# Will this change to a Trainium2 kernel pass its check?

The kernel runs 3 model parts in a row (ditl, santa, persimmon) on the 8 cores of one Trainium2 chip. It is written with Tile and Bass and kept as a source tree under src/, which a build step joins into one file. The check builds it, runs it in the instruction-level simulator with the race detector on, and compares the outputs with a reference. The source before the change passes.

## The change

~~~diff
--- a/src/ditl/attention.py
+++ b/src/ditl/attention.py
@@ -9,13 +9,6 @@
     lo, free = 64 * h, 64 - 64 * h
     queries = m.q[:, h, g].rearrange("p r i -> p (r i)")
     keys = m.k[:, h].rearrange("p g r i -> p (g r i)")
-    def score(i):
-        def f(pair, b):
-            q = queries[:, i * 128 : (i + 1) * 128]
-            return nc.tensor.matmul(pair[:, b, :], q, keys[:, b * 512 : (b + 1) * 512], start=True, stop=True)
-        return f
-    def maxima(i):
-        return lambda pair: (pair.rearrange("p b f -> p (b f)"), m.mw[:, index, free + i : free + i + 1])
     def key(j):
         def f(bank):
             last = nc.tensor.matmul(bank, keys[:, j * 128 : (j + 1) * 128], queries, start=True, stop=True)
@@ -47,33 +40,41 @@
         nc.scalar.wait_ge(s.pe.sem, s.pe.up(last))
         s.act.up(nc.scalar.copy(mix[:], t))
         s.free(s.act, mix)
-    return Unit([score(i) for i in range(4)], [maxima(i) for i in range(4)], turn, shift, [key(j) for j in range(8)], weigh, norm, after if h else None)
-def half(env, m, s, g):
-    nc, read = env.nc, []
-    for p in range(2):
-        pair = env.arena.bank(2 * p, 2)
-        for b in range(2):
-            q = m.q[:, 0, 0].rearrange("p r i -> p (r i)")[:, (2 * p + b) * 128 : (2 * p + b + 1) * 128]
-            last = nc.tensor.matmul(pair[:, b, :], q, m.k[:, 0, g].rearrange("p r i -> p (r i)"), start=True, stop=True)
-        nc.vector.wait_ge(s.pe.sem, s.pe.up(last))
-        read.append(s.dve.up(nc.vector.tensor_reduce(out=m.mx[:, g, 2 * p : 2 * p + 2], in_=pair, axis=AX, op=MAX, negate=True)))
-    return read
+    return Unit(turn, shift, [key(j) for j in range(8)], weigh, norm, after if h else None)
+def maxima(env, m, s, g, step, b, i):
+    nc, pair = env.nc, env.arena.bank(2 * (step % 2), 2)
+    flat = lambda t, rows, h, part: t[rows, h, part].rearrange("p r i -> p (r i)")
+    for h in range(2):
+        rows = slice(64 * h, 64 * h + 64)
+        last = nc.tensor.matmul(pair[:, h, :], flat(m.q, rows, h, g)[:, i * 128 : (i + 1) * 128], flat(m.k, rows, h, b), start=True, stop=True)
+    nc.vector.wait_ge(s.pe.sem, s.pe.up(last))
+    return s.dve.up(nc.vector.tensor_reduce(out=m.mx[:, g, b, :, i], in_=pair, axis=AX, op=MAX, negate=True))
+def combine(env, m, s, g):
+    env.nc.vector.wait_ge(s.dve.sem, s.dve.n)
+    for h in range(2):
+        out = m.mw[:, 2 * g + h, 64 - 64 * h : 68 - 64 * h]
+        n = s.dve.up(env.nc.vector.tensor_tensor(out=out, in0=m.mx[:, g, 0, h], in1=m.mx[:, g, 1, h], op=MIN))
+    return n
+def first(env, m, s, b):
+    read = [0, 0]
+    for i in range(4):
+        env.nc.tensor.wait_ge(s.dve.sem, read[i % 2])
+        read[i % 2] = maxima(env, m, s, 0, i, b, i)
+    s.free(s.pe, m.q, m.k, *env.arena.banks(0, 2))
+    s.free(s.dve, m.mx, *env.arena.banks(0, 2))
 def early(env, m):
     with section(env, "a_early", 1) as s:
-        half(env, m, s, 0)
-        s.free(s.pe, m.q, m.k, *env.arena.banks(0, 2))
-        s.free(s.dve, m.mx, *env.arena.banks(0, 2))
+        first(env, m, s, 0)
 def run(env, m):
     nc, c = env.nc, env.consts
-    def first(s):
-        read = half(env, m, s, 1)
+    def start(s):
         qkv.last(env, m, s)
-        nc.vector.wait_ge(s.dve.sem, read[1])
-        return read, s.dve.up(nc.vector.tensor_tensor(out=m.mw[:, 0, 64:68], in0=m.mx[:, 0], in1=m.mx[:, 1], op=MIN))
+        return combine(env, m, s, 0)
     with section(env, "a_attention", 1) as s:
         p = Pipeline(env, s, cfg.SCALE)
         late = {(3, 2): lambda: mod.gate(env, m, s, 0, 2, nc.vector)}
-        p.run([unit(env, m, g, h) for g in range(2) for h in range(2)], first, late, lambda bank: warm.half(env, bank))
+        scores = [lambda u=u: maxima(env, m, s, 1, u, u % 2, u // 2) for u in range(8)]
+        p.run([unit(env, m, g, h) for g in range(2) for h in range(2)], start, scores, lambda: combine(env, m, s, 1), late, lambda bank: warm.half(env, bank))
         s.free(s.pe, m.q, m.k, m.v, m.pt, m.mw, m.mixq, c.ident, c.ones, c.blocks, *env.arena.banks(0))
         s.free(s.dve, m.q, m.mw, m.mx, m.rec, m.mixq, c.blocks, *env.arena.banks(0, 2, 6, 7))
         s.free(s.act, m.pt, *env.arena.banks(4, 5), at=max(p.freed))
--- a/src/ditl/layer.py
+++ b/src/ditl/layer.py
@@ -48,7 +48,7 @@
     warm.up(env, 14, 5)
     qkv.first(env, m)
     attention.early(env, m)
-    qkv.second(env, m)
+    qkv.second(env, m, lambda s: attention.first(env, m, s, 1))
     env.stream.behind(m.xt)
     weights.mod(env, 1)
     weights.out(env)
--- a/src/ditl/pipeline.py
+++ b/src/ditl/pipeline.py
@@ -1,9 +1,9 @@
-from src.common.types import ACT, AX, BF16, MAX
+from src.common.types import ACT, BF16
 TURNED = slice(448, 512)
+SCORES = {(0, 0): 0, (0, 2): 1, (0, 4): 2, (0, 6): 3, (1, 0): 4, (1, 1): 5, (1, 3): 6, (1, 5): 7}
 class Unit:
-    def __init__(self, scores, maxima, turn, shift, keys, weigh, norm, after=None):
-        self.scores, self.maxima, self.turn, self.shift = scores, maxima, turn, shift
-        self.keys, self.weigh, self.norm, self.after = keys, weigh, norm, after
+    def __init__(self, turn, shift, keys, weigh, norm, after=None):
+        self.turn, self.shift, self.keys, self.weigh, self.norm, self.after = turn, shift, keys, weigh, norm, after
 class Pipeline:
     def __init__(self, env, s, scale):
         self.env, self.nc, self.s, self.scale = env, env.nc, s, scale
@@ -12,21 +12,9 @@
         self.late = None
     def out(self, k):
         return self.env.arena.bank(6 + k % 2)
-    def score(self, units, k, step):
-        if k >= len(units):
-            return
-        nc, s, unit, i = self.nc, self.s, units[k], step // 2
-        pair = self.env.arena.bank(2 * (i % 2), 2)
-        if step % 2 == 0:
-            nc.tensor.wait_ge(s.dve.sem, self.read[i % 2])
-        last = unit.scores[i](pair, step % 2)
-        if step % 2:
-            nc.vector.wait_ge(s.pe.sem, s.pe.up(last))
-            src, dst = unit.maxima[i](pair)
-            self.read[i % 2] = self.maxed = s.dve.up(nc.vector.tensor_reduce(out=dst, in_=src, axis=AX, op=MAX, negate=True))
     def turn(self, unit, k):
         nc, s, t = self.nc, self.s, self.out(k)[:, TURNED].bitcast(BF16)
-        nc.tensor.wait_ge(s.dve.sem, self.maxed)
+        nc.tensor.wait_ge(s.dve.sem, self.maxed[k // 2])
         nc.tensor.wait_ge(s.act.sem, self.copied)
         nc.vector.wait_ge(s.pe.sem, s.pe.up(unit.turn(t)))
         self.ready = s.dve.up(unit.shift(t))
@@ -38,12 +26,10 @@
             nc.vector.wait_ge(s.pe.sem, s.pe.up(last))
             unit.norm(s, self.out(k))
             self.late = (unit, self.out(k), s.dve.n) if unit.after else None
-    def run(self, units, first, steps, idle):
+    def run(self, units, start, scores, combine, steps, idle):
         nc, s = self.nc, self.s
-        self.read, self.maxed = first(s)
+        self.maxed = [start(s), None]
         self.turn(units[0], 0)
-        for step in range(2):
-            self.score(units, 1, step)
         before, normed = None, [0, 0]
         for k, unit in enumerate(units):
             if k:
@@ -62,14 +48,19 @@
                     nc.tensor.wait_ge(s.act.sem, self.copied)
                     idle(6 + (k + 1) % 2)
                     self.turn(units[k + 1], k + 1)
-                self.score(units, k + 1 + (j > 5), (j + 2) % 8)
+                if (k, j) in SCORES:
+                    step = SCORES[k, j]
+                    nc.tensor.wait_ge(s.dve.sem, self.read[step % 2])
+                    self.read[step % 2] = scores[step]()
+                    if step == 7:
+                        self.maxed[1] = combine()
                 if before:
                     self.weigh(units, *before)
                     normed[before[0] % 2] = s.dve.n if before[1] == 7 else normed[before[0] % 2]
                 before = (k, j, self.freed[b])
                 if (k, j) in steps:
                     steps[k, j]()
-                elif k + 1 == len(units):
+                elif k > 1:
                     idle(0)
                 if j == 2 and self.late:
                     late, bank, count = self.late
--- a/src/ditl/plan.py
+++ b/src/ditl/plan.py
@@ -35,7 +35,7 @@
     "mw": ([128, 4, 128], BF16, A + 54 * KB + 256),
     "mixq": ([128, 8, 128], BF16, A + 55 * KB + 256),
     "rec": ([128, 4, 4], F32, A + 57 * KB + 256),
-    "mx": ([128, 2, 4], F32, A + 57 * KB + 320),
+    "mx": ([128, 2, 2, 2, 4], F32, A + 57 * KB + 320),
     "mix0": ([128, 512], BF16, A + 58 * KB),
     "mix1": ([128, 512], BF16, A + 59 * KB),
     **{f"mixes{g}": ([128, 8, 64], BF16, A + (60 + g) * KB) for g in range(2)},
--- a/src/ditl/qkv.py
+++ b/src/ditl/qkv.py
@@ -8,7 +8,6 @@
 def prepare(env, m):
     nc = env.nc
     for h, lo in ((0, 64), (1, 0)):
-        nc.vector.memset(m.q[lo : lo + 64, h], 0.0)
         nc.vector.memset(m.k[lo : lo + 64, h], 1.0)
     nc.vector.memset(m.mw[:], 0.0)
 def fold(env, m, which):
@@ -58,10 +57,12 @@
                 s.act.up(nc.scalar.activation(out, src, ACT.Identity, bias=bias))
         for up in {nc.vector: s.dve, nc.scalar: s.act}[engines[0]], {nc.vector: s.dve, nc.scalar: s.act}[engines[1]]:
             s.free(up, (m.q, m.k)[i], *self.env.arena.banks(b))
-    def values(self, b):
+    def values(self, b, between=None):
         nc, m, s, c, ps = self.nc, self.m, self.s, self.env.consts, self.env.arena.bank(b)
         nc.tensor.matmul(ps.rearrange("p (j f) -> p j f", j=4), c.ones[0:1, :], m.vrow[:].unsqueeze(1).broadcast_to([1, 4, 128]), start=True, stop=False, skip_group_check=True)
         for j in range(4):
+            if j == 2 and between:
+                between(s)
             for k in range(8):
                 for r in range(2):
                     last = nc.tensor.matmul(ps[64 * r : 64 * r + 64, 128 * j : 128 * j + 128], self.xs[:, 2 * j + r, k, :], m.wf[:, V, k, :], start=False, stop=k == 7, skip_group_check=True)
@@ -80,12 +81,12 @@
         half.turned(Q, 1, (nc.vector, nc.scalar))
         half.values(4)
         free(env, m, s, m.xs0, (0, 4))
-def second(env, m):
+def second(env, m, between):
     nc = env.nc
     with section(env, "a_qkv1", 0) as s:
         half = Half(env, m, s, 1)
-        half.turned(K, 5, (nc.vector, nc.scalar))
-        half.values(6)
+        half.turned(K, 5, (nc.scalar, nc.scalar))
+        half.values(6, between)
         free(env, m, s, m.xs1, (5, 6))
 def last(env, m, s):
     half = Half(env, m, s, 1)
~~~

## Review

The diff adds a call to attention.first inside the qkv.second section and removes the memset of m.q in prepare. Who writes, frees and guards m.q and m.k, and which engines do so in src/ditl/qkv.py?

~~~text
$ cat -n src/ditl/qkv.py | sed -n '1,80p'
1	from src.common.section import section
2	from src.common.types import ACT, ADD, MUL
3	from src.ditl import mod
4	Q, K, V = range(3)
5	def load(env, m):
6	    for i, n in enumerate("qkv"):
7	        env.nc.sync.dma_start(out=m.b3[:, i, :], in_=env.ins[f"ditl_b_{n}"][:].unsqueeze(0))
8	def prepare(env, m):
9	    nc = env.nc
10	    for h, lo in ((0, 64), (1, 0)):
11	        nc.vector.memset(m.q[lo : lo + 64, h], 0.0)
12	        nc.vector.memset(m.k[lo : lo + 64, h], 1.0)
13	    nc.vector.memset(m.mw[:], 0.0)
14	def fold(env, m, which):
15	    nc, a, c, w = env.nc, env.arena, env.consts, env.stream.get("a_qkv")
16	    with section(env, "a_fold", which) as s:
17	        ps = a.bank(6)
18	        mod.first_columns(env, m, s, ps)
19	        ready = s.dve.n
20	        nc.scalar.wait_ge(s.dve.sem, ready)
21	        for k in range(8):
22	            scale = m.cols[:, k : k + 1]
23	            if k < 5:
24	                nc.vector.wait_ge(s.dve.sem, ready)
25	                s.dve.up(nc.vector.tensor_scalar(out=m.wf[:, :, k, :], in0=w[:, :, k, :], scalar1=scale, scalar2=None, op0=MUL))
26	            else:
27	                s.act.up(nc.scalar.activation(m.wf[:, :, k, :], w[:, :, k, :], ACT.Copy, scale=scale))
28	        nc.tensor.wait_ge(s.dve.sem, ready)
29	        for i in (Q, K):
30	            col = ps[:, 16 + i : 17 + i]
31	            for k in range(8):
32	                nc.tensor.matmul(col, w[:, i, k, :], m.sh[:, k : k + 1], start=k == 0, stop=False)
33	            nc.tensor.matmul(col, m.b3[0:1, i, :], c.ones[0:1, 0:1], start=False, stop=True)
34	        row = ps[0:1, 128:256]
35	        for k in range(8):
36	            nc.tensor.matmul(row, m.sh[:, k : k + 1], w[:, V, k, :], start=k == 0, stop=False)
37	        nc.vector.wait_ge(s.pe.sem, s.pe.up(nc.tensor.matmul(row, c.ones[0:1, 0:1], m.b3[0:1, V, :], start=False, stop=True)))
38	        s.dve.up(nc.vector.tensor_copy(m.qkb[:], ps[:, 16:18]))
39	        s.dve.up(nc.vector.tensor_copy(m.vrow[:], row))
40	        s.free(s.pe, w, m.z0, m.sh, m.b3, c.ones, *a.banks(6))
41	        s.free(s.dve, w, m.sh, m.cols, m.bm1, m.wf, m.qkb, m.vrow, *a.banks(6))
42	        s.free(s.act, w, m.cols, m.wf)
43	class Half:
44	    def __init__(self, env, m, s, g):
45	        self.env, self.m, self.s, self.g, self.nc, self.xs = env, m, s, g, env.nc, (m.xs0, m.xs1)[g]
46	    def turned(self, i, b, engines):
47	        nc, m, s, ps = self.nc, self.m, self.s, self.env.arena.bank(b)
48	        for k in range(8):
49	            last = nc.tensor.matmul(ps, m.wf[:, i, k, :], self.xs[:, :, k, :], start=k == 0, stop=k == 7)
50	        n = s.pe.up(last)
51	        for h, eng in enumerate(engines):
52	            rows = slice(64 * h, 64 * h + 64)
53	            out, src, bias = (m.q, m.k)[i][rows, h, self.g].rearrange("p r i -> p (r i)"), ps[rows], m.qkb[rows, i : i + 1]
54	            eng.wait_ge(s.pe.sem, n)
55	            if eng is nc.vector:
56	                s.dve.up(nc.vector.tensor_scalar_add(out, src, bias))
57	            else:
58	                s.act.up(nc.scalar.activation(out, src, ACT.Identity, bias=bias))
59	        for up in {nc.vector: s.dve, nc.scalar: s.act}[engines[0]], {nc.vector: s.dve, nc.scalar: s.act}[engines[1]]:
60	            s.free(up, (m.q, m.k)[i], *self.env.arena.banks(b))
61	    def values(self, b):
62	        nc, m, s, c, ps = self.nc, self.m, self.s, self.env.consts, self.env.arena.bank(b)
63	        nc.tensor.matmul(ps.rearrange("p (j f) -> p j f", j=4), c.ones[0:1, :], m.vrow[:].unsqueeze(1).broadcast_to([1, 4, 128]), start=True, stop=False, skip_group_check=True)
64	        for j in range(4):
65	            for k in range(8):
66	                for r in range(2):
67	                    last = nc.tensor.matmul(ps[64 * r : 64 * r + 64, 128 * j : 128 * j + 128], self.xs[:, 2 * j + r, k, :], m.wf[:, V, k, :], start=False, stop=k == 7, skip_group_check=True)
68	        nc.scalar.wait_ge(s.pe.sem, s.pe.up(last))
69	        s.act.up(nc.scalar.copy(m.v[:, 4 * self.g : 4 * self.g + 4, :, 0:64], ps.rearrange("p (j h f) -> p j h f", j=4, h=2)))
70	        s.free(s.act, m.v, *self.env.arena.banks(b))
71	def free(env, m, s, xs, banks):
72	    s.free(s.pe, m.wf, xs, m.vrow, env.consts.ones, *env.arena.banks(*banks))
73	    s.free(s.dve, m.qkb)
74	    s.free(s.act, m.qkb)
75	def first(env, m):
76	    nc = env.nc
77	    with section(env, "a_qkv0", 0) as s:
78	        half = Half(env, m, s, 0)
79	        half.turned(K, 0, (nc.vector, nc.scalar))
80	        half.turned(Q, 1, (nc.vector, nc.scalar))
~~~

Lines 50-60 of src/ditl/qkv.py show that the producers of K write m.k with an increment on s.dve or s.act, and lines 61-67 show values() waiting for neither before its matmuls. The inserted attention.first reads m.k of half 1, so this is a first open hazard. The diff also drops the memset of line 11 for the 64 rows of m.q per head (64 to 127 for head 0, 0 to 63 for head 1). How do turn, shift and key in src/ditl/attention.py use m.q and m.mw?

~~~text
$ cat -n src/ditl/attention.py | sed -n '1,80p'
1	from src.ditl.pipeline import Pipeline, Unit
2	from src.common import warm
3	from src.common.section import section
4	from src.common.types import AX, BF16, MAX, MIN, MUL
5	from src.ditl import config as cfg
6	from src.ditl import mod, qkv
7	def unit(env, m, g, h):
8	    nc, c, index = env.nc, env.consts, 2 * g + h
9	    lo, free = 64 * h, 64 - 64 * h
10	    queries = m.q[:, h, g].rearrange("p r i -> p (r i)")
11	    keys = m.k[:, h].rearrange("p g r i -> p (g r i)")
12	    def score(i):
13	        def f(pair, b):
14	            q = queries[:, i * 128 : (i + 1) * 128]
15	            return nc.tensor.matmul(pair[:, b, :], q, keys[:, b * 512 : (b + 1) * 512], start=True, stop=True)
16	        return f
17	    def maxima(i):
18	        return lambda pair: (pair.rearrange("p b f -> p (b f)"), m.mw[:, index, free + i : free + i + 1])
19	    def key(j):
20	        def f(bank):
21	            last = nc.tensor.matmul(bank, keys[:, j * 128 : (j + 1) * 128], queries, start=True, stop=True)
22	            return last, bank, m.pt[:, index % 2, j, :]
23	        return f
24	    def turn(t):
25	        return nc.tensor.transpose(t, m.mw[:, index, :], c.ident[:])
26	    def shift(t):
27	        out = queries[free : free + 64].rearrange("p (b f) -> p b f", b=4)
28	        src = t[free : free + 64].unsqueeze(1).broadcast_to([64, 4, 128])
29	        return nc.vector.tensor_tensor(out=out, in0=src, in1=c.blocks[free : free + 64], op=MUL)
30	    def weigh(j, bank):
31	        for i in range(4):
32	            last = nc.tensor.matmul(bank[:, 65 * i : 65 * i + 65], m.pt[:, index % 2, j, i * 128 : (i + 1) * 128], m.v[:, j, h, :],
33	                                    start=j == 0 and i == 0, stop=j == 7, skip_group_check=True)
34	        return last
35	    def norm(s, bank):
36	        out = bank[:, 0:260].rearrange("p (t f) -> p t f", t=4)
37	        rec = m.rec[:, index, :]
38	        n = s.dve.up(nc.vector.reciprocal(rec, out[:, :, 64]))
39	        nc.vector.wait_ge(s.dve.sem, n)
40	        s.dve.up(nc.vector.tensor_tensor(out=m.mixq[:, 4 * g : 4 * g + 4, lo : lo + 64], in0=out[:, :, 0:64],
41	                                         in1=rec.unsqueeze(2).broadcast_to([128, 4, 64]), op=MUL))
42	    def after(s, bank, n):
43	        t, mix = bank.bitcast(BF16)[:, 0:512], (m.mix0, m.mix1)[g]
44	        nc.tensor.wait_ge(s.dve.sem, n)
45	        for i in range(4):
46	            last = nc.tensor.transpose(t[:, i * 128 : (i + 1) * 128], m.mixq[:, 4 * g + i, :], c.ident[:])
47	        nc.scalar.wait_ge(s.pe.sem, s.pe.up(last))
48	        s.act.up(nc.scalar.copy(mix[:], t))
49	        s.free(s.act, mix)
50	    return Unit([score(i) for i in range(4)], [maxima(i) for i in range(4)], turn, shift, [key(j) for j in range(8)], weigh, norm, after if h else None)
51	def half(env, m, s, g):
52	    nc, read = env.nc, []
53	    for p in range(2):
54	        pair = env.arena.bank(2 * p, 2)
55	        for b in range(2):
56	            q = m.q[:, 0, 0].rearrange("p r i -> p (r i)")[:, (2 * p + b) * 128 : (2 * p + b + 1) * 128]
57	            last = nc.tensor.matmul(pair[:, b, :], q, m.k[:, 0, g].rearrange("p r i -> p (r i)"), start=True, stop=True)
58	        nc.vector.wait_ge(s.pe.sem, s.pe.up(last))
59	        read.append(s.dve.up(nc.vector.tensor_reduce(out=m.mx[:, g, 2 * p : 2 * p + 2], in_=pair, axis=AX, op=MAX, negate=True)))
60	    return read
61	def early(env, m):
62	    with section(env, "a_early", 1) as s:
63	        half(env, m, s, 0)
64	        s.free(s.pe, m.q, m.k, *env.arena.banks(0, 2))
65	        s.free(s.dve, m.mx, *env.arena.banks(0, 2))
66	def run(env, m):
67	    nc, c = env.nc, env.consts
68	    def first(s):
69	        read = half(env, m, s, 1)
70	        qkv.last(env, m, s)
71	        nc.vector.wait_ge(s.dve.sem, read[1])
72	        return read, s.dve.up(nc.vector.tensor_tensor(out=m.mw[:, 0, 64:68], in0=m.mx[:, 0], in1=m.mx[:, 1], op=MIN))
73	    with section(env, "a_attention", 1) as s:
74	        p = Pipeline(env, s, cfg.SCALE)
75	        late = {(3, 2): lambda: mod.gate(env, m, s, 0, 2, nc.vector)}
76	        p.run([unit(env, m, g, h) for g in range(2) for h in range(2)], first, late, lambda bank: warm.half(env, bank))
77	        s.free(s.pe, m.q, m.k, m.v, m.pt, m.mw, m.mixq, c.ident, c.ones, c.blocks, *env.arena.banks(0))
78	        s.free(s.dve, m.q, m.mw, m.mx, m.rec, m.mixq, c.blocks, *env.arena.banks(0, 2, 6, 7))
79	        s.free(s.act, m.pt, *env.arena.banks(4, 5), at=max(p.freed))
80	        s.free(s.act, *env.arena.banks(6, 7))
~~~

The hazard on m.k in the changed a_qkv1 section depends on what section() orders by itself. Where is section defined, and which places enter one?

~~~text
$ grep -rnE 'def section|with section|class .*(Section|Sem|Counter)' src
src/ditl/mod.py:63:    with section(env, "a_mod1", 2) as s:
src/ditl/ln.py:8:    with section(env, "a_ln1") as s:
src/ditl/ln.py:27:    with section(env, "a_split", 2) as s:
src/ditl/attention.py:62:    with section(env, "a_early", 1) as s:
src/ditl/attention.py:73:    with section(env, "a_attention", 1) as s:
src/ditl/ffn.py:13:    with section(env, f"a_up{partner}{g}", which) as s:
src/ditl/ffn.py:39:    with section(env, "a_downp", 1) as s:
src/ditl/ffn.py:54:    with section(env, f"a_down{g}", which) as s:
src/ditl/qkv.py:16:    with section(env, "a_fold", which) as s:
src/ditl/qkv.py:77:    with section(env, "a_qkv0", 0) as s:
src/ditl/qkv.py:85:    with section(env, "a_qkv1", 0) as s:
src/ditl/out.py:41:    with section(env, "a_out0", 0) as s:
src/ditl/out.py:48:    with section(env, "a_columns1", 2) as s:
src/ditl/out.py:51:    with section(env, "a_level0", 1) as s:
src/ditl/out.py:62:    with section(env, "a_out1", 2) as s:
src/common/warm.py:16:    with section(env, "warm", which) as s:
src/common/section.py:10:class Section:
src/common/section.py:18:def section(env, name, which=0):
src/santa/layer.py:28:        with section(env, "b_level0", 1) as s:
src/santa/layer.py:33:        with section(env, "b_turn0", 1) as s:
src/santa/layer.py:62:        with section(env, "b_ln2", 0) as s:
src/santa/layer.py:87:        with section(env, "b_ln2b", 1) as s:
src/santa/layer.py:92:        with section(env, "b_ln2c", 1) as s:
src/santa/layer.py:107:    with section(env, f"b_sum{g}{nbs[0]}", which) as s:
src/santa/layer.py:190:    with section(env, f"b_last{b}", b % 2) as s:
src/santa/fold.py:29:    with section(env, "b_fold", 1) as s:
src/santa/fold.py:41:    with section(env, "b_bias", 0) as s:
src/santa/attention.py:70:    with section(env, "b_attention") as s:
src/santa/ffn.py:18:    with section(env, "b_up1", 0) as s:
src/santa/ffn.py:37:    with section(env, f"b_up{g}{part}", part % 2) as s:
src/santa/ffn.py:57:    with section(env, f"b_down{g}{nb}", i % 2) as s:
src/santa/qkv.py:6:    with section(env, "b_kv", 1) as s:
src/santa/qkv.py:29:    with section(env, "b_q1") as s:
src/santa/qkv.py:37:    with section(env, "b_order", 2) as s:
src/santa/out.py:37:    with section(env, "b_out", which) as s:
src/santa/out.py:62:    with section(env, "b_x1", which) as s:
src/santa/out.py:66:    with section(env, "b_bd", 0) as s:
src/persimmon/rotate.py:11:    with section(env, "c_rotate") as s:
src/persimmon/out.py:9:    with section(env, "c_out") as s:
src/persimmon/keys.py:6:    with section(env, "c_keys", which) as s:
~~~

Lines 26-29 of src/ditl/attention.py show shift() filling the 64 free rows of m.q over 4 blocks of 128 columns. Many sections exist; the class is at src/common/section.py:10. What do entering, counting and freeing in it order?

~~~text
$ cat -n src/common/section.py | sed -n '1,60p'
1	from contextlib import contextmanager
2	ENGINES = ("pe", "act", "dve", "pool", "sp")
3	class Count:
4	    def __init__(self, sem):
5	        self.sem, self.n = sem, 0
6	    def up(self, inst, by=1):
7	        inst.then_inc(self.sem, by)
8	        self.n += by
9	        return self.n
10	class Section:
11	    def __init__(self, sems, done):
12	        self.done = done
13	        for name, sem in zip(ENGINES, sems):
14	            setattr(self, name, Count(sem))
15	    def free(self, count, *tensors, at=None):
16	        self.done.setdefault((count.sem, count.n if at is None else at), []).extend(t[:] for t in tensors)
17	@contextmanager
18	def section(env, name, which=0):
19	    done = {}
20	    s = Section(env.sems[which], done)
21	    with env.tc.tile_critical(name=name, done=done):
22	        yield s
23	        for e in ENGINES:
24	            c = getattr(s, e)
25	            if c.n:
26	                done.setdefault((c.sem, c.n), [])
~~~

The diff removes the assignment of self.read from run() and still indexes self.read[step % 2]. Where is read initialised in src/ditl/pipeline.py, and what stands ahead of each score, turn and key matmul on the tensor engine?

~~~text
$ cat -n src/ditl/pipeline.py | sed -n '1,80p'
1	from src.common.types import ACT, AX, BF16, MAX
2	TURNED = slice(448, 512)
3	class Unit:
4	    def __init__(self, scores, maxima, turn, shift, keys, weigh, norm, after=None):
5	        self.scores, self.maxima, self.turn, self.shift = scores, maxima, turn, shift
6	        self.keys, self.weigh, self.norm, self.after = keys, weigh, norm, after
7	class Pipeline:
8	    def __init__(self, env, s, scale):
9	        self.env, self.nc, self.s, self.scale = env, env.nc, s, scale
10	        self.read, self.freed = [0, 0], [0, 0]
11	        self.tiles = self.copied = 0
12	        self.late = None
13	    def out(self, k):
14	        return self.env.arena.bank(6 + k % 2)
15	    def score(self, units, k, step):
16	        if k >= len(units):
17	            return
18	        nc, s, unit, i = self.nc, self.s, units[k], step // 2
19	        pair = self.env.arena.bank(2 * (i % 2), 2)
20	        if step % 2 == 0:
21	            nc.tensor.wait_ge(s.dve.sem, self.read[i % 2])
22	        last = unit.scores[i](pair, step % 2)
23	        if step % 2:
24	            nc.vector.wait_ge(s.pe.sem, s.pe.up(last))
25	            src, dst = unit.maxima[i](pair)
26	            self.read[i % 2] = self.maxed = s.dve.up(nc.vector.tensor_reduce(out=dst, in_=src, axis=AX, op=MAX, negate=True))
27	    def turn(self, unit, k):
28	        nc, s, t = self.nc, self.s, self.out(k)[:, TURNED].bitcast(BF16)
29	        nc.tensor.wait_ge(s.dve.sem, self.maxed)
30	        nc.tensor.wait_ge(s.act.sem, self.copied)
31	        nc.vector.wait_ge(s.pe.sem, s.pe.up(unit.turn(t)))
32	        self.ready = s.dve.up(unit.shift(t))
33	    def weigh(self, units, k, j, n):
34	        nc, s, unit = self.nc, self.s, units[k]
35	        nc.tensor.wait_ge(s.act.sem, n)
36	        last = unit.weigh(j, self.out(k))
37	        if j == 7:
38	            nc.vector.wait_ge(s.pe.sem, s.pe.up(last))
39	            unit.norm(s, self.out(k))
40	            self.late = (unit, self.out(k), s.dve.n) if unit.after else None
41	    def run(self, units, first, steps, idle):
42	        nc, s = self.nc, self.s
43	        self.read, self.maxed = first(s)
44	        self.turn(units[0], 0)
45	        for step in range(2):
46	            self.score(units, 1, step)
47	        before, normed = None, [0, 0]
48	        for k, unit in enumerate(units):
49	            if k:
50	                nc.tensor.wait_ge(s.act.sem, self.freed[self.tiles % 2])
51	                idle(4 + self.tiles % 2)
52	            nc.tensor.wait_ge(s.dve.sem, self.ready)
53	            for j in range(8):
54	                b = self.tiles % 2
55	                self.tiles += 1
56	                nc.tensor.wait_ge(s.act.sem, self.freed[b])
57	                last, src, dst = unit.keys[j](self.env.arena.bank(4 + b))
58	                nc.scalar.wait_ge(s.pe.sem, s.pe.up(last))
59	                self.freed[b] = s.act.up(nc.scalar.activation(dst, src, ACT.Exp, scale=self.scale))
60	                if j == 7 and k + 1 < len(units):
61	                    nc.tensor.wait_ge(s.dve.sem, normed[(k + 1) % 2])
62	                    nc.tensor.wait_ge(s.act.sem, self.copied)
63	                    idle(6 + (k + 1) % 2)
64	                    self.turn(units[k + 1], k + 1)
65	                self.score(units, k + 1 + (j > 5), (j + 2) % 8)
66	                if before:
67	                    self.weigh(units, *before)
68	                    normed[before[0] % 2] = s.dve.n if before[1] == 7 else normed[before[0] % 2]
69	                before = (k, j, self.freed[b])
70	                if (k, j) in steps:
71	                    steps[k, j]()
72	                elif k + 1 == len(units):
73	                    idle(0)
74	                if j == 2 and self.late:
75	                    late, bank, count = self.late
76	                    late.after(s, bank, count)
77	                    self.late, self.copied = None, s.act.n
78	        self.weigh(units, *before)
79	        for _ in range(6):
80	            idle(0)
~~~

The lines of src/ditl/qkv.py read so far end at line 80. The changed second() passes two scalar engines to turned(); what do second() and last() do with K and Q of half 1, and which waits does last() place?

~~~text
$ cat -n src/ditl/qkv.py | sed -n '80,110p'
80	        half.turned(Q, 1, (nc.vector, nc.scalar))
81	        half.values(4)
82	        free(env, m, s, m.xs0, (0, 4))
83	def second(env, m):
84	    nc = env.nc
85	    with section(env, "a_qkv1", 0) as s:
86	        half = Half(env, m, s, 1)
87	        half.turned(K, 5, (nc.vector, nc.scalar))
88	        half.values(6)
89	        free(env, m, s, m.xs1, (5, 6))
90	def last(env, m, s):
91	    half = Half(env, m, s, 1)
92	    half.turned(Q, 7, (env.nc.scalar, env.nc.scalar))
93	    s.free(s.pe, m.wf, m.xs1)
94	    s.free(s.act, m.qkb)
~~~

Two hazards stand open. Section and Count add no wait of their own; the ACT writes of K half 1 precede attention.first without a PE wait, and Q half 1 from last() (line 92) precedes step 0 at (0, 0), where freed[0] is 0. Where does a doc say what tile_critical orders inside?

~~~text
$ grep -rnE 'tile_critical|race[ _]detect|vector clock|happens.before' docs
(library or docs, not printed)
~~~

The diff grows m.mx at A + 57 * KB + 320 and drops the memset of m.q. Which lines of src/ditl place the tiles mx, rec, q and k, and do neighbours share those bytes?

~~~text
$ grep -rnE '"(q|k|mx|rec|mixq|mw|mix0|v|pt)":|57 \* KB|\bKB\b.*=|m\.mx|prepare\(|\.second\(|\.early\(' src/ditl
src/ditl/layer.py:43:    qkv.prepare(env, m)
src/ditl/layer.py:50:    attention.early(env, m)
src/ditl/layer.py:51:    qkv.second(env, m)
src/ditl/layer.py:57:    mod.second(env, m)
src/ditl/layer.py:69:    out.second(env, m)
src/ditl/plan.py:20:    "pt": ([128, 2, 8, 512], BF16, A + 12 * KB),
src/ditl/plan.py:32:    "q": ([128, 2, 2, 8, 64], BF16, A + 44 * KB),
src/ditl/plan.py:33:    "k": ([128, 2, 2, 8, 64], BF16, A + 48 * KB),
src/ditl/plan.py:34:    "v": ([128, 8, 2, 65], BF16, A + 52 * KB),
src/ditl/plan.py:35:    "mw": ([128, 4, 128], BF16, A + 54 * KB + 256),
src/ditl/plan.py:36:    "mixq": ([128, 8, 128], BF16, A + 55 * KB + 256),
src/ditl/plan.py:37:    "rec": ([128, 4, 4], F32, A + 57 * KB + 256),
src/ditl/plan.py:38:    "mx": ([128, 2, 4], F32, A + 57 * KB + 320),
src/ditl/plan.py:39:    "mix0": ([128, 512], BF16, A + 58 * KB),
src/ditl/attention.py:59:        read.append(s.dve.up(nc.vector.tensor_reduce(out=m.mx[:, g, 2 * p : 2 * p + 2], in_=pair, axis=AX, op=MAX, negate=True)))
src/ditl/attention.py:65:        s.free(s.dve, m.mx, *env.arena.banks(0, 2))
src/ditl/attention.py:72:        return read, s.dve.up(nc.vector.tensor_tensor(out=m.mw[:, 0, 64:68], in0=m.mx[:, 0], in1=m.mx[:, 1], op=MIN))
src/ditl/attention.py:78:        s.free(s.dve, m.q, m.mw, m.mx, m.rec, m.mixq, c.blocks, *env.arena.banks(0, 2, 6, 7))
src/ditl/qkv.py:8:def prepare(env, m):
~~~

The grep of docs/ pointed to docs/trainium-docs/programming-models/02-tile.md, lines 118 to 140, where a section body is raw Bass with no waits added by Tile between its instructions. src/ditl/plan.py:38-39 settles m.mx: 2*2*2*4*4 = 128 bytes from 57 KB + 320 end at 57 KB + 448, below 58 KB. What do the rules on done order in a section body?

~~~text
$ cat -n docs/trainium-docs/programming-models/02-tile.md | sed -n '114,176p'
(library or docs, not printed)
~~~

src/ditl/layer.py:43-51 calls prepare, early and second. Which calls stand around those lines?

~~~text
$ cat -n src/ditl/layer.py | sed -n '30,75p'
30	        feed_forward_half(env, cc, load_keys)
31	def attention_half(env, cc, load_next):
32	    nc, m = env.nc, env.ditl
33	    pack = start(env)
34	    load_next(env)
35	    c = consts.build(env)
36	    mod.silu(env, m)
37	    ln.first(env, m)
38	    exchange.gather(cc, 0, m.z0[:], m.part0[:], "R i f -> S R (i f)")
39	    for g, xs in enumerate((m.xs0, m.xs1)):
40	        exchange.gather(cc, 1 + g, xs[:], m.xt[:, g], "R p k i -> S p R k i")
41	    consts.build_rest(env)
42	    ln.split(env, m)
43	    qkv.prepare(env, m)
44	    qkv.fold(env, m, 1)
45	    pack.turn(nc, env.arena.bank(7), c.ident)
46	    pack.out(nc, m.bmod[:], "b_mod", "b_up")
47	    consts.build_sums(env)
48	    warm.up(env, 14, 5)
49	    qkv.first(env, m)
50	    attention.early(env, m)
51	    qkv.second(env, m)
52	    env.stream.behind(m.xt)
53	    weights.mod(env, 1)
54	    weights.out(env)
55	    weights.up(env, range(4))
56	    weights.down(env, (0, 1))
57	    mod.second(env, m)
58	    exchange.gather(cc, 3, m.z1[:], m.part1[:], "R i f -> S R (i f)")
59	    attention.run(env, m)
60	    for g, (mix, mixes) in enumerate(((m.mix0, m.mixes0), (m.mix1, m.mixes1))):
61	        exchange.scatter(cc, 4 + g, mixes[:], mix[:], "R p (S i) -> S p R i")
62	    env.stream.behind(m.mix0)
63	    weights.down(env, (2,))
64	def feed_forward_half(env, cc, load_keys):
65	    m, stream = env.ditl, env.stream
66	    out.first(env, m, lambda s: fold.gains(env, env.santa, s))
67	    stream.behind(m.mix1)
68	    santa_weights.projections(env)
69	    out.second(env, m)
70	    weights.down(env, (3,), paced=True)
71	    load_keys(env, (1,), 2)
72	    exchange.to_partner(env, cc, 6, m.h2p0[:], m.h20[:])
73	    ffn.up(env, m, 0, 0, (0, 1), 0, {12: lambda s: out.level(env, m, s, 1)})
74	    ffn.up(env, m, 1, 0, (4, 6), 1, {8: lambda s: ln.turn(env, m, s, 1)})
75	    exchange.to_partner(env, cc, 7, m.h2p1[:], m.h21[:])
~~~

The diff places idle(0) from k = 2 on, writing a bank that maxima also reads. What does warm.half do, and does it carry a wait or an increment that could order PE behind ACT?

~~~text
$ grep -rnE 'def (half|up|bank|banks)\b|wait_ge|matmul|\.up\(|return .*bank|race|sems\s*=' src/common
src/common/norm.py:3:    return s.dve.up(nc.vector.bn_stats(out=work[:, 6 * i : 6 * i + 6], in_=x))
src/common/norm.py:6:    nc.vector.wait_ge(s.dve.sem, s.dve.n)
src/common/norm.py:8:    n = s.dve.up(nc.vector.bn_aggr(out=w[:, at : at + 2], in_=w[:, :at]))
src/common/norm.py:9:    nc.vector.wait_ge(s.dve.sem, n)
src/common/norm.py:10:    n = s.dve.up(nc.vector.tensor_scalar(out=v, in0=w[:, at + 1 : at + 2], scalar1=eps, scalar2=None, op0=ADD))
src/common/norm.py:12:    nc.gpsimd.wait_ge(s.dve.sem, n)
src/common/norm.py:13:    n = s.pool.up(nc.gpsimd.tensor_tensor(out=r, in0=v, in1=minus_half[rows], op=POW))
src/common/norm.py:15:    nc.vector.wait_ge(s.pool.sem, n)
src/common/norm.py:16:    return [s.dve.up(nc.vector.tensor_scalar(out=out[:, i * 512 : (i + 1) * 512], in0=part, scalar1=w[:, at : at + 1], scalar2=r, op0=SUB, op1=MUL))
src/common/norm.py:20:    nc.vector.wait_ge(s.dve.sem, s.dve.n)
src/common/norm.py:21:    s.dve.up(nc.vector.bn_aggr(out=w[:, at : at + 2], in_=w[:, :at]))
src/common/norm.py:26:    nc.tensor.wait_ge(s.dve.sem, s.dve.n)
src/common/norm.py:27:    n = s.pe.up(nc.tensor.matmul(bank[:, 0:2], pairs[:], w[:, at : at + 2], start=True, stop=True))
src/common/norm.py:28:    nc.vector.wait_ge(s.pe.sem, n)
src/common/norm.py:29:    step = lambda inst: nc.vector.wait_ge(s.dve.sem, s.dve.up(inst))
src/common/norm.py:34:    n = s.dve.up(nc.vector.tensor_scalar(out=v, in0=whole, scalar1=eps, scalar2=None, op0=ADD))
src/common/norm.py:35:    nc.gpsimd.wait_ge(s.dve.sem, n)
src/common/norm.py:36:    n = s.pool.up(nc.gpsimd.tensor_tensor(out=r, in0=v, in1=minus_half[:], op=POW))
src/common/norm.py:38:    nc.vector.wait_ge(s.pool.sem, n)
src/common/norm.py:39:    nc.vector.wait_ge(s.act.sem, acts)
src/common/norm.py:41:        s.dve.up(nc.vector.tensor_scalar(out=out[:, i * 512 : (i + 1) * 512], in0=part, scalar1=mean, scalar2=r, op0=SUB, op1=MUL))
src/common/norm.py:46:    return [(env.arena.bank(first + 2 * (k // 8) + (k % 8 > 4)).bitcast(BF16)[:, at * 128 : (at + 1) * 128]) for k in range(n) for at in ((k % 8) % 5,)]
src/common/norm.py:50:            nc.tensor.wait_ge(s.dve.sem, ready[k // 4])
src/common/norm.py:53:            yield s.pe.up(last)
src/common/warm.py:4:    return env.nc.tensor.matmul(env.arena.bank(bank), c.ones[:], c.blocks[:].rearrange("p b f -> p (b f)"), start=True, stop=True)
src/common/warm.py:5:def half(env, bank):
src/common/warm.py:7:    return env.nc.tensor.matmul(env.arena.bank(bank)[:, 0:256], c.ones[:], c.blocks[:, 0:2].rearrange("p b f -> p (b f)"), start=True, stop=True)
src/common/warm.py:10:        env.nc.tensor.wait_ge(count.sem, count.n)
src/common/warm.py:14:def up(env, n, bank, which=0):
src/common/warm.py:19:        s.pe.up(last)
src/common/bias.py:6:    return nc.tensor.matmul(bank, ones[p, 0 : bank.shape[0]], rows[p, cols], start=True, stop=stop, skip_group_check=skip_group_check)
src/common/section.py:6:    def up(self, inst, by=1):
src/common/arena.py:23:    def bank(self, i, n=1):
src/common/arena.py:25:    def banks(self, *which):
src/common/groups.py:5:    def run(self, matmuls, *outs):
src/common/groups.py:9:            self.env.nc.tensor.wait_ge(count.sem, n)
src/common/groups.py:11:        n = self.s.pe.up(matmuls(bank))
src/common/groups.py:14:            engine.wait_ge(self.s.pe.sem, n)
src/common/groups.py:16:                count.up(inst)
src/common/groups.py:18:        return bank
(44 lines in all)
~~~

Page 02-tile.md says that in a section with done Tile orders a body instruction behind what was done before with the tensors that it touches, and adds no waits between the body's own instructions. The warm.py lines printed show a wait at line 10, but no call in the diff reaches it between K writes and maxima; warm.half (lines 5-7) shows only a matmul. layer.py:50-51 runs early, then second. Does the check report the unordered ACT write and PE read?

## Verdict

1. The change moves the maxima of the g = 0 queries over K half 1 into a_qkv1, between values() steps j = 1 and 2, and the g = 1 maxima to (0, 0) onwards.
2. Before, K half 1 was read in a_attention, after a_qkv1, so Tile ordered it through the done entries of section.py:15. Q half 1 was first scored at k = 0, j = 6, behind PE waits on ACT's freed counts (pipeline.py:56, 65).
3. Now ACT writes both heads of m.k half 1 (qkv.py:58) and PE reads them in the same section. values() holds no PE wait on ACT (qkv.py:61-67), and first() waits for s.dve at 0. The s.pe wait of ACT orders the opposite direction. Section bodies get no inner waits. This fires, and weighs most.
4. Q half 1, written by ACT in last() (qkv.py:92), is read at (0, 0): the PE waits ahead are for copied = 0, freed[0] = 0 and DVE counts, none of which covers those ACT writes. This fires too.
5. m.mx ends at 57 KB + 448, below mix0 at 58 KB (plan.py:38-39): closed.
6. The dropped memset of m.q: maxima reads rows 64h to 64h+63, written by turned(), and shift() fills the other 64 before key() (attention.py:26-29, pipeline.py:52): closed.
7. idle(0) from k = 2 follows turn's wait for maxed[1], which covers the DVE reads of bank 0: closed.
8. The row-tiled matmuls of maxima, where the increment rides on head 1, stay open and are likely harmless.

Forecast: data race.

## The check

~~~text
tile_stack_ditl_santa_persimmon.py: 50 modules, 2234 lines
E   concourse.bass_interp.WorkerRaceCondition: Worker process crashed during simulation: 1 (exit code 1), 2 (exit code 1), 3 (exit code 1), 4 (exit code 1), 5 (exit code 1), 6 (exit code 1), 7 (exit code 1), 8 (exit code 1)
E   Worker 1 raised bass_rust.RaceCondition: Single-core race (core 0)
E   READ(timed_kernel/a_k_145) without proper synchronization with prior op WRITE(timed_kernel/a_k_145) which is Activation instruction #16, but this READ is only synchronized with Activation instructions through #15.
E   Prior Instruction I-643 : ACT Activation wait:S[DMAHOSTGEN2_88]>=16 out=[dt.bfloat16@timed_kernel/a_k_145_set+512:[[2048, 64], [1, 512]]] in=[dt.float32@bank5_set:[[512, 64], [1, 512]], dt.float32@timed_kernel/a_qkb_140_set+1:[[2, 64], [1, 1]], 1, 0] func=ActivationFunctionType.Identity  update:S[act0]++1 layer=timed_kernel
E   Current Instruction I-680 :  PE Matmult wait:S[pe1]>=6 out=[dt.float32@pair0_set:[[1024, 128], [1, 512]]] in=[dt.bfloat16@timed_kernel/a_k_145_set+512:[[2048, 64], [1, 512]], dt.bfloat16@timed_kernel/a_q_144_set:[[2048, 64], [1, 128]]] start_tensor_calc=True stop_tensor_calc=True tile_size=(64, 128) tile_position=(0, 0)  layer=timed_kernel
E   Prior WRITE AP: PhysicalAccessPattern(ap=[[2048, 64], [1, 512]], offset=512, dtype=dt.bfloat16, dynamic_ap_info=None, memref='timed_kernel/a_k_145', memsetref='timed_kernel/a_k_145_set', shape_register=None, bass_ap=None)
E   Current READ AP: PhysicalAccessPattern(ap=[[2048, 64], [1, 512]], offset=512, dtype=dt.bfloat16, dynamic_ap_info=None, memref='timed_kernel/a_k_145', memsetref='timed_kernel/a_k_145_set', shape_register=None, bass_ap=None)
E   Shadow view of prior WRITE:460
E   Shadow view of current READ:460
E   Prior Instruction Traceback:
E     File "test_sim_stack_ditl_santa_persimmon.py", line 1161, in test_tile_stack_ditl_santa_persimmon
E       _rtest()
E     File "test_sim_stack_ditl_santa_persimmon.py", line 867, in test_tile_stack_ditl_santa_persimmon
E       _ret = tile_stack_ditl_santa_persimmon_kernel(tc, ins, outs)
E     File "src/main.py:25, in tile_stack_ditl_santa_persimmon_kernel
E       schedule__run(env)
E     File "src/schedule.py:5, in schedule__run
E       ditl_layer__run(env, santa_layer__load, persimmon_weights__keys)
E     File "src/ditl/layer.py:29, in ditl_layer__run
E       ditl_layer__attention_half(env, cc, load_next)
E     File "src/ditl/layer.py:51, in ditl_layer__attention_half
E       ditl_qkv__second(env, m, lambda s: ditl_attention__first(env, m, s, 1))
E     File "src/ditl/qkv.py:88, in ditl_qkv__second
E       half.turned(ditl_qkv__K, 5, (nc.scalar, nc.scalar))
E     File "src/ditl/qkv.py:57, in turned
E       s.act.up(nc.scalar.activation(out, src, common_types__ACT.Identity, bias=bias))
E   Current Instruction Traceback:
E     File "test_sim_stack_ditl_santa_persimmon.py", line 1161, in test_tile_stack_ditl_santa_persimmon
E       _rtest()
E     File "test_sim_stack_ditl_santa_persimmon.py", line 867, in test_tile_stack_ditl_santa_persimmon
E       _ret = tile_stack_ditl_santa_persimmon_kernel(tc, ins, outs)
E     File "src/main.py:25, in tile_stack_ditl_santa_persimmon_kernel
E       schedule__run(env)
E     File "src/schedule.py:5, in schedule__run
E       ditl_layer__run(env, santa_layer__load, persimmon_weights__keys)
E     File "src/ditl/layer.py:29, in ditl_layer__run
E       ditl_layer__attention_half(env, cc, load_next)
E     File "src/ditl/layer.py:51, in ditl_layer__attention_half
E       ditl_qkv__second(env, m, lambda s: ditl_attention__first(env, m, s, 1))
E     File "src/ditl/qkv.py:89, in ditl_qkv__second
...
E     File "src/ditl/attention.py:49, in ditl_attention__maxima
E       last = nc.tensor.matmul(pair[:, h, :], flat(m.q, rows, h, g)[:, i * 128 : (i + 1) * 128], flat(m.k, rows, h, b), start=True, stop=True)
E   caused by RuntimeError: in instruction I-680: OpDebugInfo(OpDebugInfoData { op_name: None, tensorizer_id: None, filename: Some("tile_stack_ditl_santa_persimmon.py"), lineno: Some(598), bass_funcname: Some("ditl_attention__maxima"), kernel_name: Some("test_tile_stack_ditl_santa_persimmon:timed_kernel"), 
E   (The other workers' errors are in this exception's `raised`, and on stderr.)
1 failed
~~~

## Finding the cause

The check reported the race on K half 1, between I-643 (ACT write) and I-680 (PE read). Item 8 of the verdict left open whether the increment on the head 1 matmul covers the head 0 matmul in another row tile. Which doc lines speak of PE row tiles?

~~~text
$ grep -rnE 'row tile|row-tile|tile_position|row group' docs/trainium-docs
(library or docs, not printed)
~~~

The message shows one racing pair, that of worker 1. Does check.log name further pairs, such as an access to m.q or a bank?

~~~text
$ grep -rnE 'READ\(|WRITE\(|Race|Conflict|Warning' check.log
33:bass_rust.RaceCondition: Single-core race (core 0)
107:bass_rust.RaceCondition: Single-core race (core 5)
181:bass_rust.RaceCondition: Single-core race (core 3)
255:bass_rust.RaceCondition: Single-core race (core 7)
329:bass_rust.RaceCondition: Single-core race (core 2)
403:bass_rust.RaceCondition: Single-core race (core 6)
477:bass_rust.RaceCondition: Single-core race (core 1)
551:bass_rust.RaceCondition: Single-core race (core 4)
621:E   concourse.bass_interp.WorkerRaceCondition: Worker process crashed during simulation: 1 (exit code 1), 2 (exit code 1), 3 (exit code 1), 4 (exit code 1), 5 (exit code 1), 6 (exit code 1), 7 (exit code 1), 8 (exit code 1)
622:E   Worker 1 raised bass_rust.RaceCondition: Single-core race (core 0)
623:E   READ(timed_kernel/a_k_145) without proper synchronization with prior op WRITE(timed_kernel/a_k_145) which is Activation instruction #16, but this READ is only synchronized with Activation instructions through #15.
~~~

The check.log grep showed a RaceCondition on all 8 cores; the one pair it printed is a_k_145, for worker 1. The docs grep pointed to 01-tensor-engine.md:433, which wants a bank per row tile, and maxima has that. Does a PE wait on ACT in first(), and one after turn for Q half 1, clear the race?

The message names a PE matmul of maxima (I-680) reading m.k at offset 512, half 1, rows 0 to 63, unordered behind the ACT activation I-643 of turned(K, 5), src/ditl/qkv.py:57 changed. The change calls attention.first inside a_qkv1, the section that writes K half 1, where Tile adds no inner wait. PE waits for neither of the two ACT increments: first() waits for read[0] = 0 of s.dve, and values() places no PE wait. The same gap exists in a_attention: last() writes Q half 1 on ACT, while maxima step 0 at (0, 0) follows waits for copied = 0, freed[0] = 0 and DVE counts. The patch gives each a PE wait for s.act before its first maxima matmul; the second is likely the next report.

~~~diff
--- a/src/ditl/attention.py
+++ b/src/ditl/attention.py
@@ -57,6 +57,7 @@
     return n
 def first(env, m, s, b):
     read = [0, 0]
+    env.nc.tensor.wait_ge(s.act.sem, s.act.n)
     for i in range(4):
         env.nc.tensor.wait_ge(s.dve.sem, read[i % 2])
         read[i % 2] = maxima(env, m, s, 0, i, b, i)
--- a/src/ditl/pipeline.py
+++ b/src/ditl/pipeline.py
@@ -30,6 +30,7 @@
         nc, s = self.nc, self.s
         self.maxed = [start(s), None]
         self.turn(units[0], 0)
+        nc.tensor.wait_ge(s.act.sem, s.act.n)
         before, normed = None, [0, 0]
         for k, unit in enumerate(units):
             if k:
~~~

The kernel likely passes. In a_qkv1 PE waits for 2 ACT increments before the maxima, in a_attention for the 2 of Q half 1 before key 0. Neither ACT write waits for later PE work, so no deadlock is expected. The remaining risk is an ordering gap hidden behind the first report.

~~~text
tile_stack_ditl_santa_persimmon.py: 50 modules, 2236 lines
Relative error of output 0 in the simulator: 2.437e-03
Relative error of output 1 in the simulator: 4.868e-03
Relative error of output 2 in the simulator: 5.099e-03
1 passed
~~~

The fix was run again with one part left out at a time (lines of the changed kernel):
- src/ditl/attention.py:60: needed; without it: E   concourse.bass_interp.WorkerRaceCondition: Worker process crashed during simulation: 1 (exit code 1), 2 (exit code 1), 3 (exit code 1), 4 (exit code 1), 5 (exit code 1), 6 (exit code 1), 7 (exit c
- src/ditl/pipeline.py:33: needed; without it: E   concourse.bass_interp.WorkerRaceCondition: Worker process crashed during simulation: 1 (exit code 1), 2 (exit code 1), 3 (exit code 1), 4 (exit code 1), 5 (exit code 1), 6 (exit code 1), 7 (exit c

## Why

In the changed src/ditl/qkv.py, attention.first runs inside a_qkv1, the section in which turned(K, 5) writes half 1 of m.k on ACT. No PE wait on s.act covered those writes before the maxima matmuls, and the check raised RaceCondition on a_k_145 (I-643 against I-680). In a_attention, last() writes Q half 1 on ACT, and the PE waits on s.act ahead of maxima step 0 stood at count 0. With PE waits on s.act in first() and after the first turn in src/ditl/pipeline.py, the kernel passed; leaving out either brought WorkerRaceCondition back. The line printed for the second omission names no tile, so m.q rests on the source. Here, maxima matmuls reading a half of m.k that ACT wrote earlier in their own section raced without a PE wait covering that write, and held with one.

Read before the verdict: src/ditl/qkv.py:1-80, src/ditl/attention.py:1-80, src/common/section.py:1-60, src/ditl/pipeline.py:1-80, src/ditl/qkv.py:80-110, docs/trainium-docs/programming-models/02-tile.md:114-176, src/ditl/layer.py:30-75.
